# Will this change to a Trainium2 kernel pass its check?

The kernel runs 3 model parts in a row (loftr, citri, dsdec) on the 8 cores of one Trainium2 chip. It is written with Tile and Bass and kept as a source tree under src/, which a build step joins into one file. The check builds it, runs it in the instruction-level simulator with the race detector on, and compares the outputs with a reference. The source before the change passes.

## The change

~~~diff
--- a/src/citri/load.py
+++ b/src/citri/load.py
@@ -3,7 +3,9 @@
     a, ins = k.a, k.ins
     up, down = (ins[f"citri_w_{v}0"].rearrange("(b p) c -> p b c", p=128) for v in ("up", "down"))
     return [*((a.wup[:, 4 * i:4 * i + 4, :], up[:, 4 * i:4 * i + 4, :], ()) for i in range(2)), (a.wdown[:], down, ((k.pe, o),)),
-            (a.wsq[:], ins["citri_w_sq0"].rearrange("(b p) c -> p b c", p=128), ()), (a.wex[:], ins["citri_w_ex0"][:, :], ())]
+            (a.wsq[:], ins["citri_w_sq0"].rearrange("(b p) c -> p b c", p=128), ())]
+def excite(k):
+    return k.a.wex[:], k.ins["citri_w_ex0"][:, :], ()
 def vectors(k):
     consts.rows(k.nc.sync, k.small.taps, k.a.vr2, [k.ins["citri_taps0"]])
     consts.rows(k.nc.sync, k.small.citri, k.a.vr2b, [k.ins["citri_" + v] for v in ("g_a0", "b_a0", "b_up0", "b_down0", "b_sq0", "b_ex0", "ls0")])
--- a/src/citri/norm.py
+++ b/src/citri/norm.py
@@ -1,7 +1,7 @@
 from src.citri import conv
 from src.citri.config import ORDER, VEC
 from src.common import consts, norms
-def run(k, n, pe, wait, filled):
+def run(k, n, pe, wait, filled, more):
     nc, a = k.nc, k.a
     for i, (engine, copy, sem) in enumerate(((nc.scalar, nc.scalar.copy, k.act), (nc.vector, nc.vector.tensor_copy, k.dve), (nc.scalar, nc.scalar.copy, k.act))):
         engine.wait_ge(k.pe, pe - 2 + i)
@@ -19,7 +19,7 @@
                      [(a.c2[:, s, :], a.c2q[:, s, :], 2 * i + 2) for i, s in enumerate(spans)])
     n = filled(n)
     n = norms.deviation(k, n, a.ones10[:], 3, 128, [(a.c2q[:, b, :], n.act - 2 + b // 3) for b in range(8)], a.eps[:, 1:2], a.rs3[:])
-    consts.warm(k, 6, 18)
+    n = more(n)
     return norms.scale(k, n, a.c2, a.rs3[:], a.h3, 128, a.vc2, [VEC["g_a"] + b for b in ORDER])
 def bias(k, n):
     k.nc.vector.wait_ge(k.act, n.act)
--- a/src/citri/pair.py
+++ b/src/citri/pair.py
@@ -1,9 +1,9 @@
 from src.common import exchange
 from src.common.sections import solo
 HALF = 16
-def norm(k):
-    with solo(k, "pair", k.a.h3[:], k.a.h3p[:]):
-        exchange.to_partner(k, ((k.mark.h3, 1),), k.a.h3p[:], k.a.h3[:], k.pair.h3, k.pair.credit)
+def norm(k, more, *tensors):
+    with solo(k, "pair", k.a.h3[:], k.a.h3p[:], *tensors):
+        exchange.to_partner(k, ((k.mark.h3, 1),), k.a.h3p[:], k.a.h3[:], k.pair.h3, k.pair.credit, more)
         k.nc.gpsimd.nop().then_inc(k.mark.pair, 1)
     k.tc.no_sync_barrier()
 def parts(k, n):
--- a/src/citri/plan.py
+++ b/src/citri/plan.py
@@ -1,8 +1,8 @@
-WUP, WDOWN, WSQ, WEX = 11, 13, 14, 15
+WUP, WDOWN, WSQ, WEX = 5, 7, 8, 15
 DENSE = (
-    "ones10 vc2 diag wup wdown wsq wex vr3 vc3 csb cs turn ub mu2 c2 c2q rs3 gb2 hid2 pat rot wkv qs qpad whose "
+    "ones10 vc2 diag wup wdown wsq vr3 vc3 csb cs turn ub mu2 c2 c2q rs3 gb2 hid2 pat qs qpad whose "
 )
 PAIR = (
-    "ident brow pat y0o gb2 h3p psend vc2 wdown wsq ysb wuk wukT wq3 lat3 lat4 latT3 latT4 "
+    "ident brow pat y0o gb2 h3p psend vc2 wdown wsq ysb wukT lat3 latT3 rot wkv wex "
 )
 
--- a/src/citri/up.py
+++ b/src/citri/up.py
@@ -4,7 +4,7 @@
 from src.common import stream
 from src.common.gemm import block, product
 from src.common.ops import AF, OP
-def run(k, n, own, free=(), between=None):
+def run(k, n, own, dve=0, free=(), between=None):
     nc, a = k.nc, k.a
     x, j, width = (a.h3, 0, 129) if own else (a.h3p, 1, 128)
     if not own:
@@ -13,7 +13,7 @@
         out = a.f32(o % 4)
         if o >= 4 or not own:
             nc.tensor.wait_ge(k.act, n.act + o - 3 if o >= 4 else free[o])
-        ready = [[(k.dve, n.dve - 7 + i), stream.landed(k, WUP + b // 4)] if own and o == 0 else [] for i, b in enumerate(ORDER)]
+        ready = [[(k.dve, dve - 7 + i), stream.landed(k, WUP + b // 4)] if own and o == 0 else [] for i, b in enumerate(ORDER)]
         product(k, out[:, 0:width], ((block(a.wup, b, o), x[:, i, 0:width], *ready[i]) for i, b in enumerate(ORDER))).then_inc(k.pe, 1)
         if own:
             at = VEC["b_up"] + o
--- a/src/common/arena.py
+++ b/src/common/arena.py
@@ -54,9 +54,9 @@
 W3B = [(f"wuv{b}", [128, 2048], BF) for b in range(4)]
 W4 = [(f"latT{b}", [128, 4, 512], BF) for b in range(3)]
 DIAG = [("diag", [128, 8, 11, 128], BF)]
-DIAGB = [("wq3", [128, 16, 384], BF), ("wo3", [128, 16, 256], BF)]
-DIAGC = [("wdown3", [128, 24, 256], BF)]
-OWN = [*((f"latT{b}", [128, 4, 512], BF) for b in range(3, 6)), ("wsq", [128, 8, 128], BF), ("wex", [128, 1024], BF), *((f"lat{b}", [128, 4, 512], BF) for b in range(6)),
+DIAGB = [*((f"latT{b}", [128, 4, 512], BF) for b in range(3, 6)), ("wo3", [128, 16, 256], BF)]
+LATE = [("wdown3", [128, 24, 256], BF)]
+OWN = [("wq3", [128, 16, 384], BF), ("wsq", [128, 8, 128], BF), ("wex", [128, 1024], BF), *((f"lat{b}", [128, 4, 512], BF) for b in range(6)),
        ("rot", [128, 6, 4, 64], BF),
        ("wkv", [128, 16, 72], BF), ("wuk", [128, 4, 2, 128], BF), ("wukT", [128, 2, 512], BF)]
 def plan():
@@ -83,8 +83,8 @@
     f = put("w4", h, W4)
     g = put("diag", f, DIAG)
     put("diagb", f, DIAGB, g - f)
-    put("diagc", f, DIAGC, 12288)
     put("own", g, OWN)
+    put("late", g, LATE, 12288)
     return spots, marks
 class Arena:
     def __init__(self, nc):
--- a/src/common/exchange.py
+++ b/src/common/exchange.py
@@ -9,7 +9,7 @@
             cc.wait_inc(recv, inc, acquire=[dst])
         return cc.last_trigger
 GATHER = dict(repeat="R p f -> S p R f")
-def to_partner(k, ready, dst, src, there, credit=None):
+def to_partner(k, ready, dst, src, there, credit=None, more=None):
     pool = k.nc.gpsimd
     for arm in pool.switch_core_id(n=CHIP_ARMS):
         other = target(arm, arm.logical % 8 ^ 1)
@@ -19,4 +19,6 @@
         pool.remote_dma(dst, src, remote_sem=there, local_sem=k.sent.pair, **other)
         if credit:
             pool.remote_sem_update(remote_sem=credit, local_sem=k.sent.pair, **other)
+        if more:
+            more(arm)
 
--- a/src/dsdec/load.py
+++ b/src/dsdec/load.py
@@ -8,15 +8,14 @@
     return k.a.wuk[:], k.ins["dsdec_w_uk"].rearrange("(b p) h e -> p b h e", p=128), ()
 def rotary(k):
     return k.a.rot[:], k.ins["dsdec_rot_past"].rearrange("b (p j) c -> p b j c", p=128), ()
-def second(k, pe):
-    return [(k.a.wq3[:], k.ins["dsdec_w_q"].rearrange("(b p) c -> p b c", p=128), ((k.pe, pe),))]
+def queries(k):
+    return k.a.wq3[:], k.ins["dsdec_w_q"].rearrange("(b p) c -> p b c", p=128), ()
 def latent(k):
     k.nc.sync.dma_start(out=k.a.wkv[:], in_=k.ins["dsdec_w_kv"].rearrange("(b p) c -> p b c", p=128)).then_inc(k.small.latent, 16)
-def third(k, pe):
-    first, *rest = (values(k, b) for b in range(4))
-    return [(*first[:2], ((k.pe, pe),)), *rest, (k.a.wo3[:], k.ins["dsdec_w_o"].rearrange("(b p) c -> p b c", p=128), ())]
+def third(k):
+    return [*(cache(k, b) for b in range(4, 6)), *(values(k, b) for b in range(4))]
 def fourth(k):
-    return [columns_of(k, k.a.wgate, "gate"), columns_of(k, k.a.wupg, "up")]
+    return [(k.a.wo3[:], k.ins["dsdec_w_o"].rearrange("(b p) c -> p b c", p=128), ()), columns_of(k, k.a.wgate, "gate"), columns_of(k, k.a.wupg, "up")]
 def sixth(k):
     w = k.ins["dsdec_w_down"].rearrange("(r i) c -> i r c", r=8)
     t = k.a.wdown3[:].rearrange("p (r o) c -> p r o c", o=3)
--- a/src/dsdec/plan.py
+++ b/src/dsdec/plan.py
@@ -1,10 +1,10 @@
-LAT, WUK, ROT, WQ, WUV, WO, WGATE, WUP, WDOWN = (2, 3, 6, 7, 8, 9), 10, 16, 17, 18, 22, 23, 24, 25
+LAT, WUK, WQ, ROT, WUV, WO, WGATE, WUP, WDOWN = (4, 10, 11, 13, 16, 17), 9, 12, 14, 18, 22, 23, 24, 25
 GATE = (
-    "ident eps e2r sq sqb vc2 gl wex x3f x3 x3q xg vc3 r3 r3c ones10 wq3 wkv qn qr turn wukT rot rotT lat5 latT5 wuv0 wuv1 wuv2 wuv3 wo3 wdown hid2 precv yT y0o y1T "
+    "ident eps e2r sq sqb vc2 gl wex x3f x3 x3q xg vc3 r3 r3c ones10 wq3 wkv qn qr turn wukT rot rotT lat4 lat5 latT4 latT5 wuv0 wuv1 wuv2 wuv3 wdown hid2 precv yT y0o y1T "
 )
 ATTEND = (
     "ones5 ident eps qall qpad kvall latn lsq newg lrs vc3 krt turn latT0 latT1 latT2 latT3 latT4 latT5 rotT newT P smx sown snew dg PT whose pn PTn lat0 lat1 lat2 lat3 lat4 lat5 ctxT wuv0 wuv1 wuv2 "
-    "wuv3 wgate wupg fall "
+    "wuv3 wo3 wgate wupg fall "
 )
 PROJECT = (
     "ones5 wo3 mixall "
--- a/src/loftr/plan.py
+++ b/src/loftr/plan.py
@@ -1,9 +1,9 @@
-WQ, WO, WMUP, WMDOWN = 0, 1, 4, 5
+WQ, WO, WMUP, WMDOWN = range(4)
 STATE = (
     "ident ones5 ones10 ones11 e0 eps edge x vr1 vr1b brow vc1 xh st1 mv1 rs1 hT neg ek kk vv qT sn sd wk wv wq wo vr2 vr2b vc2 gl vr3 "
     "csb "
 )
 DENSE = (
-    "ident e0 eps edge lat0 lat1 lat2 lat3 lat4 lat5 latT0 latT1 latT2 sall sn sd qT neg mixT x brow wo x1b ones5 mu1 c1 c1q rs2 h2 gb1 vc1 wmup hid1 wmdown y0c y0o "
+    "ident e0 eps edge lat0 lat1 lat2 latT0 latT1 latT2 wuk wq3 sall sn sd qT neg mixT x brow wo x1b ones5 mu1 c1 c1q rs2 h2 gb1 vc1 wmup hid1 wmdown y0c y0o "
 )
 
--- a/src/schedule.py
+++ b/src/schedule.py
@@ -50,30 +50,31 @@
         n = norm2.bias(k, n)
         n = conv.diagonals(k, n, range(8))
         n = down.begin(k, n)
-        stream.run(k, plan3.LAT[0], [load3.cache(k, b) for b in range(2)])
-        stream.run(k, plan1.WMUP, load.weights(k, "w_mup", "w_mdown"))
-        stream.run(k, plan3.LAT[2], [*(load3.cache(k, b) for b in range(2, 6)), load3.keys(k)])
-        n = cache.latents(k, n, 0, ((1, 6, 0),))
-        consts.warm(k, 5, 16)
+        stream.run(k, plan1.WMUP, [*load.weights(k, "w_mup", "w_mdown"), load3.cache(k, 0)])
+        consts.warm(k, 5, 30)
         n = state.total(k, n)
         n = query.mix(k, n)
         n = o = oproj.run(k, n)
-        n = mlp.norm(k, n, *between(k, 1, (3, 4, 0, 0)))
+        n = mlp.norm(k, n, *between(k, 0, (3, 4, 0, 0)))
         n = mlp.up(k, n)
         n = vectors.turn(k, n)
         n = mlp.down(k, n)
         stream.run(k, plan2.WUP, load2.second(k, o.pe))
-        stream.run(k, plan3.ROT, [load3.rotary(k)])
+        stream.run(k, plan3.WUK, [load3.keys(k), *(load3.cache(k, b) for b in range(1, 3)), load3.queries(k)])
         down.bias(k)
-        load3.latent(k)
         n, ready = conv.edges(k, n)
         n = conv.run(k, n, ready, lambda n: out.copy(k, out.turn(k, n), n.pe + 1, k.mark.y0r))
         c = n.pe
         n = vectors.blank(k, n)
-        n = norm2.run(k, n, c, *between(k, 2, (4, 5, 0, 0)))
+        pe, banks = [], ((6, 7, 0, 0),)
+        def more(n):
+            pe.append(n.pe)
+            return cache.turned(k, n, 2, banks)
+        n = norm2.run(k, n, c, *between(k, 1, (4, 5, 0, 0)), more)
         k.nc.vector.wait_ge(k.dve, n.dve)
         k.nc.vector.nop().then_inc(k.mark.h3, 1)
-        n = u = up.run(k, n, True)
+        n, d = cache.copied(k, n, 2, banks, pe[0]), n.dve
+        n = u = up.run(k, n, True, d)
         close(k, n, "dense")
     k.tc.no_sync_barrier()
     return n, [u.act - 3 + b for b in range(4)]
@@ -81,10 +82,12 @@
     with section(k, "pair", "0123", plan2.PAIR, ("gate", 3, "e2s hid2 wup wgate psend", "4567")):
         n = vectors.pad(k, n, k.a.wgate)
         n = cache.keys(k, n, 4)
-        n = cache.latents(k, n, 3, ((6, 7, 0), (5, 4, 0)))
+        n = cache.latents(k, n, 3, ((6, 7, 0),))
         before = n.act
-        stream.run(k, plan3.WQ, load3.second(k, n.pe + 1))
-        n = up.run(k, n, False, free, down.rows(k, n, before))
+        stream.behind(k, 2)
+        stream.run(k, plan3.LAT[3], [load3.cache(k, 3), load3.rotary(k), load2.excite(k)])
+        load3.latent(k)
+        n = up.run(k, n, False, free=free, between=down.rows(k, n, before))
         n = n._replace(pe=n.pe + 1)
         n = gate.sums(k, n, k.mark.gate)
         m, act = n, n.act
@@ -96,7 +99,8 @@
 def third(k, n):
     a = k.a
     with section(k, "gate", "01234567", plan3.GATE, ("kvs", 1, "kvs"), ("qs", 2, "qs y1r")):
-        stream.run(k, plan3.WUV, load3.third(k, n.pe + 1))
+        stream.behind(k, 3)
+        stream.run(k, plan3.LAT[4], load3.third(k))
         n = down.own(k, n, range(6))
         consts.warm(k, 5, 16)
         n = gate.excite(k, n)
@@ -110,15 +114,16 @@
         k.nc.tensor.wait_ge(k.mark.qs, 2)
         n = g = down.gated(k, n, h.act)
         n = cache.rotary(k, n, (1, 2, 3))
-        n = cache.latents(k, n, 5, ((4, 0, 0),))
+        n = cache.latents(k, n, 4, ((4, 0, 0), (5, 7, 0)))
         n = out2.turn(k, n, g.dve, k.mark.y1r)
-        consts.warm(k, 5, 30)
+        k.nc.tensor.wait_ge(k.mark.y1r, 1)
+        consts.warm(k, 6, 30)
         close(k, n, "gate")
     return n
 def fourth(k, n):
     with section(k, "attend", "0123456", plan3.ATTEND, ("mixs", 1, "mixs")):
-        stream.behind(k, 2)
-        stream.run(k, plan3.WGATE, load3.fourth(k))
+        stream.behind(k, 4)
+        stream.run(k, plan3.WO, load3.fourth(k))
         t = latent.turn(k, n)
         n = p = scores.pack(k, t)
         n = final.blank(k, n)
@@ -155,17 +160,18 @@
     state.gather(k)
     stream.release(k)
     n, free = second(k, n)
-    pair.norm(k)
+    pair.norm(k, lambda arm: rows.arm_sends(k, arm, out.places(k, k.y0), k.far.y0, k.sent.y0), k.y0[:, :], a.y0r[:])
+    stream.release(k)
     n = half(k, n, free)
     gate.gather(k)
-    k.tc.no_sync_barrier()
+    stream.release(k)
     pair.parts(k, n)
     got = []
     query3.scatter(k, lambda: got.append(third(k, n)))
     (n,) = got
     stream.release(k)
-    with solo(k, "rows1", k.y0[:, :], k.y1[:, :], a.y0r[:], a.y1r[:]):
-        rows.send(k, (out.places(k, k.y0), k.far.y0, k.sent.y0, ()), (out2.places(k, k.y1), k.far.y1, k.sent.y1, ((k.mark.y1r, 1),)))
+    with solo(k, "rows1", k.y1[:, :], a.y1r[:]):
+        rows.send(k, (out2.places(k, k.y1), k.far.y1, k.sent.y1, ((k.mark.y1r, 1),)))
         k.nc.gpsimd.nop().then_inc(k.mark.rows1, 1)
     k.tc.no_sync_barrier()
     n = fourth(k, n)
@@ -185,7 +191,7 @@
     oproj3.gather_o(k)
     stream.release(k)
     with section(k, "mlp", "2356", plan3.MLP, ("hid3", 1, "hid3")):
-        stream.behind(k, 3)
+        stream.behind(k, 5)
         stream.run(k, plan3.WDOWN, load3.sixth(k))
         n = mlp3.norm(k, n)
         n = mlp3.gate(k, n, k.mark.hid3)
~~~

## Review

The diff makes src/schedule.py call cache.turned and cache.copied, adds more to norm2.run, and moves loads of stream.run behind further calls of stream.behind, with further calls of stream.release. This look, from those names in the diff, asks where these functions are defined, who calls them, and what stands at each stream.behind and stream.release.

~~~text
$ grep -rnE 'def (turned|copied|latents|between|behind|release|landed|run|arm_sends|places|solo|section|warm|close|keys|rotary)\b|stream\.(behind|release)|cache\.(turned|copied|latents)|mark\.y0r' src
src/citri/down.py:24:    def between(o):
src/citri/norm.py:4:def run(k, n, pe, wait, filled):
src/citri/conv.py:24:def run(k, n, ready, half):
src/citri/up.py:7:def run(k, n, own, free=(), between=None):
src/citri/out.py:10:def places(k, every):
src/schedule.py:38:def between(k, b, bank):
src/schedule.py:42:        return cache.turned(k, n, b, (bank,))
src/schedule.py:43:    return wait, lambda n: cache.copied(k, n, b, (bank,), before[0], alone=True)
src/schedule.py:47:        stream.behind(k, 1)
src/schedule.py:56:        n = cache.latents(k, n, 0, ((1, 6, 0),))
src/schedule.py:70:        n = conv.run(k, n, ready, lambda n: out.copy(k, out.turn(k, n), n.pe + 1, k.mark.y0r))
src/schedule.py:84:        n = cache.latents(k, n, 3, ((6, 7, 0), (5, 4, 0)))
src/schedule.py:113:        n = cache.latents(k, n, 5, ((4, 0, 0),))
src/schedule.py:120:        stream.behind(k, 2)
src/schedule.py:152:def run(k):
src/schedule.py:156:    stream.release(k)
src/schedule.py:166:    stream.release(k)
src/schedule.py:186:    stream.release(k)
src/schedule.py:188:        stream.behind(k, 3)
src/common/sections.py:2:def section(k, name, banks, names, *ready):
src/common/sections.py:5:def solo(k, mark, *tensors):
src/common/sections.py:7:def close(k, n, name):
src/common/stream.py:2:def run(k, first, loads):
src/common/stream.py:10:def landed(k, i):
src/common/stream.py:14:def release(k):
src/common/stream.py:18:def behind(k, i):
src/common/rows.py:8:def arm_sends(k, arm, places, far, sent, ready=()):
src/common/rows.py:22:def landed(k, every, far, count, own, mark):
src/common/consts.py:22:def warm(k, bank, count):
src/loftr/norm.py:40:def run(k, n):
src/loftr/out.py:15:def places(k, every):
src/loftr/oproj.py:4:def run(k, n):
src/dsdec/cache.py:4:def keys(k, n, bank):
src/dsdec/cache.py:11:def turned(k, n, first, banks):
src/dsdec/cache.py:20:def copied(k, n, first, banks, pe, alone=False):
src/dsdec/cache.py:29:def latents(k, n, first, banks):
src/dsdec/cache.py:32:def rotary(k, n, banks):
src/dsdec/load.py:7:def keys(k):
src/dsdec/load.py:9:def rotary(k):
~~~

The grep placed turned, copied and latents in src/dsdec/cache.py lines 11 to 29 and listed the stream calls, with three releases and three behind calls in src/schedule.py. This look, from the grep's hits, asks which banks, waits and landed indices the cache functions use.

~~~text
$ cat -n src/dsdec/cache.py | sed -n '1,50p'
1	from src.common import stream
2	from src.dsdec.plan import LAT, ROT, WUK
3	from src.common import transposes
4	def keys(k, n, bank):
5	    nc, a = k.nc, k.a
6	    stream.wait(nc.tensor, k, WUK)
7	    transposes.turn(k, bank, ((a.wuk[:, c, h, :], h * 512 + c * 128) for h in range(2) for c in range(4))).then_inc(k.pe, 1)
8	    nc.vector.wait_ge(k.pe, n.pe + 1)
9	    nc.vector.tensor_copy(a.wukT[:].rearrange("p h c -> p (h c)"), a.bf(bank)).then_inc(k.dve, 1)
10	    return n._replace(pe=n.pe + 1, dve=n.dve + 1)
11	def turned(k, n, first, banks):
12	    for i, (*pair, act, dve) in enumerate(banks):
13	        for h in range(2):
14	            k.nc.tensor.wait_ge(*((k.dve, dve) if h else (k.act, act)))
15	            if h == 0:
16	                stream.wait(k.nc.tensor, k, LAT[first + i])
17	            cols = [slice(128 * (2 * h + c), 128 * (2 * h + c) + 128) for c in range(2)]
18	            transposes.turn(k, pair[h], ((k.a.lat[first + i][:, j, cols[c]], c * 512 + j * 128) for c in range(2) for j in range(4))).then_inc(k.pe, 1)
19	    return n._replace(pe=n.pe + 2 * len(banks))
20	def copied(k, n, first, banks, pe, alone=False):
21	    nc = k.nc
22	    act, dve = (nc.scalar, nc.scalar.copy, k.act), (nc.vector, nc.vector.tensor_copy, k.dve)
23	    for i, (*pair, _, _) in enumerate(banks):
24	        for h, (engine, copy, sem) in enumerate((dve if alone else act, dve)):
25	            engine.wait_ge(k.pe, pe + 2 * i + h + 1)
26	            copy(k.a.latT[first + i][:, 2 * h:2 * h + 2, :].rearrange("p c s -> p (c s)"), k.a.bf(pair[h])).then_inc(sem, 1)
27	    m = len(banks)
28	    return n._replace(act=n.act + (0 if alone else m), dve=n.dve + (2 * m if alone else m))
29	def latents(k, n, first, banks):
30	    banks = [(x, y, n.act + left, n.dve + left) for x, y, left in banks]
31	    return copied(k, turned(k, n, first, banks), first, banks, n.pe)
32	def rotary(k, n, banks):
33	    nc, a = k.nc, k.a
34	    stream.wait(nc.tensor, k, ROT)
35	    for i in range(3):
36	        bank = a.bf(banks[i])
37	        transposes.turn(k, banks[i], ((a.rot[:, 2 * i + b, j, :], b * 512 + j * 128) for b in range(2) for j in range(4))).then_inc(k.pe, 1)
38	        engine, copy, sem = ((nc.scalar, nc.scalar.copy, k.act) if i == 1 else (nc.vector, nc.vector.tensor_copy, k.dve))
39	        engine.wait_ge(k.pe, n.pe + i + 1)
40	        copy(a.rotT[:, 2 * i:2 * i + 2, :].rearrange("p b s -> p (b s)"), bank[0:64, :]).then_inc(sem, 1)
41	    return n._replace(pe=n.pe + 3, act=n.act + 1, dve=n.dve + 2)
~~~

In src/dsdec/cache.py, copied lines 22 to 24 put one half on scalar and one on vector unless alone, turned line 14 waits for the given act and dve counts, and more passes zeros for banks 6 and 7. This look asks what order and sections surround the hunks of src/schedule.py.

~~~text
$ cat -n src/schedule.py | sed -n '30,109p'
30	        n = query.project(k, n)
31	        n = load2.taps(k, n)
32	        n = load2.columns(k, n)
33	        n = load.columns(k, n)
34	        n = consts.means(k, n)
35	        n = state.blank(k, n)
36	        close(k, n, "state")
37	    return n
38	def between(k, b, bank):
39	    before = []
40	    def wait(n):
41	        before.append(n.pe)
42	        return cache.turned(k, n, b, (bank,))
43	    return wait, lambda n: cache.copied(k, n, b, (bank,), before[0], alone=True)
44	def second(k, n):
45	    a = k.a
46	    with section(k, "dense", "0123", plan1.DENSE + plan2.DENSE, ("h3", 1, "wuk", "4567"), ("y0r", 3, "y0r h3")):
47	        stream.behind(k, 1)
48	        n = vectors.columns(k, n)
49	        n = mlp.bias(k, n)
50	        n = norm2.bias(k, n)
51	        n = conv.diagonals(k, n, range(8))
52	        n = down.begin(k, n)
53	        stream.run(k, plan3.LAT[0], [load3.cache(k, b) for b in range(2)])
54	        stream.run(k, plan1.WMUP, load.weights(k, "w_mup", "w_mdown"))
55	        stream.run(k, plan3.LAT[2], [*(load3.cache(k, b) for b in range(2, 6)), load3.keys(k)])
56	        n = cache.latents(k, n, 0, ((1, 6, 0),))
57	        consts.warm(k, 5, 16)
58	        n = state.total(k, n)
59	        n = query.mix(k, n)
60	        n = o = oproj.run(k, n)
61	        n = mlp.norm(k, n, *between(k, 1, (3, 4, 0, 0)))
62	        n = mlp.up(k, n)
63	        n = vectors.turn(k, n)
64	        n = mlp.down(k, n)
65	        stream.run(k, plan2.WUP, load2.second(k, o.pe))
66	        stream.run(k, plan3.ROT, [load3.rotary(k)])
67	        down.bias(k)
68	        load3.latent(k)
69	        n, ready = conv.edges(k, n)
70	        n = conv.run(k, n, ready, lambda n: out.copy(k, out.turn(k, n), n.pe + 1, k.mark.y0r))
71	        c = n.pe
72	        n = vectors.blank(k, n)
73	        n = norm2.run(k, n, c, *between(k, 2, (4, 5, 0, 0)))
74	        k.nc.vector.wait_ge(k.dve, n.dve)
75	        k.nc.vector.nop().then_inc(k.mark.h3, 1)
76	        n = u = up.run(k, n, True)
77	        close(k, n, "dense")
78	    k.tc.no_sync_barrier()
79	    return n, [u.act - 3 + b for b in range(4)]
80	def half(k, n, free):
81	    with section(k, "pair", "0123", plan2.PAIR, ("gate", 3, "e2s hid2 wup wgate psend", "4567")):
82	        n = vectors.pad(k, n, k.a.wgate)
83	        n = cache.keys(k, n, 4)
84	        n = cache.latents(k, n, 3, ((6, 7, 0), (5, 4, 0)))
85	        before = n.act
86	        stream.run(k, plan3.WQ, load3.second(k, n.pe + 1))
87	        n = up.run(k, n, False, free, down.rows(k, n, before))
88	        n = n._replace(pe=n.pe + 1)
89	        n = gate.sums(k, n, k.mark.gate)
90	        m, act = n, n.act
91	        n = down.partial(k, n, range(1), act)
92	        n = gate.squeeze(k, n, k.mark.gate)
93	        n = down.partial(k, n, range(1, 8), act)
94	        close(k, n, "pair")
95	    return n
96	def third(k, n):
97	    a = k.a
98	    with section(k, "gate", "01234567", plan3.GATE, ("kvs", 1, "kvs"), ("qs", 2, "qs y1r")):
99	        stream.run(k, plan3.WUV, load3.third(k, n.pe + 1))
100	        n = down.own(k, n, range(6))
101	        consts.warm(k, 5, 16)
102	        n = gate.excite(k, n)
103	        n = w = down.own(k, n, range(6, 8))
104	        consts.warm(k, 5, 20)
105	        n = gate.forward(k, n)
106	        n = f = query3.norm(k, n)
107	        n = h = down.scaled(k, n, w.pe)
108	        n = query3.project(k, n, f, k.mark.kvs)
109	        n = query3.absorb(k, n, k.mark.qs)
~~~

The diff requests banks 6 and 7 with zero waits inside norm2.run; the schedule lines show y0r copied inside conv.run, and a section tuple naming y0r with count 3; the order of the y0 sends is unknown. This look, from section and stream in the printed hits, asks where src/common defines the sections, the streams and arm_sends, and where it names the marks.

~~~text
$ grep -rnE 'mark\.(y0r|h3|pair)|def (section|solo|close|run|landed|release|behind|wait|arm_sends)\(|getattr|core_barrier|k\.landed|streamed|critical|then_inc\(mark|stream\[|y0r' src/common
src/common/arena.py:27:KEEP = [("y0c", [128, 4, 182], BF), ("y0o", [128, 4, 128], BF), ("y0r", [128, 2, 512], BF)]
src/common/arena.py:96:        self.lat, self.latT, self.wuv = ([getattr(self, f"{name}{b}") for b in range(count)] for name, count in (("lat", 6), ("latT", 6), ("wuv", 4)))
src/common/arena.py:97:        self.y2r = [getattr(self, f"y2r{q}") for q in range(4)]
src/common/arena.py:100:        return [getattr(self, n)[:] for n in names.split()] + [self.bank[int(b)][:] for b in banks]
src/common/sections.py:2:def section(k, name, banks, names, *ready):
src/common/sections.py:3:    done = {(getattr(k.fin, name), CLOSERS): k.a.pick(names, banks)} | {(getattr(k.mark, m), value): k.a.pick(*what) for m, value, *what in ready}
src/common/sections.py:4:    return k.tc.tile_critical(name=name, done=done)
src/common/sections.py:5:def solo(k, mark, *tensors):
src/common/sections.py:6:    return k.tc.tile_critical(name=mark, done={(getattr(k.mark, mark), 1): list(tensors)})
src/common/sections.py:7:def close(k, n, name):
src/common/sections.py:10:        engine.nop().then_inc(getattr(k.fin, name), 1)
src/common/stream.py:2:def run(k, first, loads):
src/common/stream.py:10:def landed(k, i):
src/common/stream.py:12:def wait(engine, k, i):
src/common/stream.py:14:def release(k):
src/common/stream.py:18:def behind(k, i):
src/common/rows.py:8:def arm_sends(k, arm, places, far, sent, ready=()):
src/common/rows.py:22:def landed(k, every, far, count, own, mark):
src/common/rows.py:27:    sp.nop().then_inc(mark, 1)
src/common/kernel.py:10:MARKS = "state gate kvs qs mixs os hid3 pair y0 y0r y1r h3 parts rows1 y1 out0 out1 out2 out3"
~~~

The schedule lines left open what the tuple with y0r and 3 makes the section do. This look, from the section and solo definitions at src/common/sections.py lines 2 and 5, asks who signals and who waits there, and which tensors each section hands over.

~~~text
$ cat -n src/common/sections.py | sed -n '1,30p'
1	CLOSERS = 4
2	def section(k, name, banks, names, *ready):
3	    done = {(getattr(k.fin, name), CLOSERS): k.a.pick(names, banks)} | {(getattr(k.mark, m), value): k.a.pick(*what) for m, value, *what in ready}
4	    return k.tc.tile_critical(name=name, done=done)
5	def solo(k, mark, *tensors):
6	    return k.tc.tile_critical(name=mark, done={(getattr(k.mark, mark), 1): list(tensors)})
7	def close(k, n, name):
8	    for engine, sem, count in ((k.nc.tensor, k.pe, n.pe), (k.nc.scalar, k.act, n.act), (k.nc.vector, k.dve, n.dve), (k.nc.gpsimd, k.pool, n.pool)):
9	        engine.wait_ge(sem, count)
10	        engine.nop().then_inc(getattr(k.fin, name), 1)
~~~

The sections file shows that a section passes tile_critical a done that maps marks with counts to tensors; in the printed schedule y0r 3 stands for y0r and h3, and h3 1 for wuk and banks 4 to 7. This look, from the diff's hunk in src/common/arena.py, asks which overlays hold wuv, wq3, wex, latT3 and wo3.

~~~text
$ cat -n src/common/arena.py | sed -n '24,101p'
24	    ("qT", [128, 4, 182], BF), ("mixT", [128, 4, 182], BF), ("x1b", [128, 4, 182], BF), ("c1", [128, 4, 182], BF), ("c1q", [128, 4, 182], BF),
25	    ("mu1", [128, 182], F32), ("rs2", [128, 182], F32), ("h2", [128, 4, 183], BF), ("gb1", [128, 8], F32), ("hid1", [128, 8, 182], BF),
26	]
27	KEEP = [("y0c", [128, 4, 182], BF), ("y0o", [128, 4, 128], BF), ("y0r", [128, 2, 512], BF)]
28	ACT2 = [
29	    ("ub", [128, 8, 128], BF), ("c2", [128, 8, 128], BF), ("c2q", [128, 8, 128], BF), ("mu2", [128, 128], F32), ("rs3", [128, 128], F32),
30	    ("h3", [128, 8, 129], BF), ("gb2", [128, 8], F32), ("h3p", [128, 8, 129], BF),
31	    ("hid2", [128, 8, 2, 132], BF), ("pat", [128, 14], BF), ("precv", [128, 8, 128], BF), ("yT", [128, 8, 128], BF), ("ysb", [128, 8], BF),
32	    ("e2s", [128, 121], BF), ("e2r", [128, 8, 121], BF), ("sq", [128, 4], F32), ("sqb", [128, 1], BF), ("gl", [128, 3, 8], F32),
33	    ("y1T", [128, 8, 128], BF), ("y1r", [128, 1024], BF),
34	]
35	ACT3 = [
36	    ("x3f", [128, 8, 48], F32), ("x3", [128, 8, 48], BF), ("x3q", [128, 8, 48], BF), ("xg", [128, 16, 48], BF), ("r3", [128, 48], F32), ("r3c", [48, 1], F32),
37	    ("qn", [128, 2, 48], BF), ("qr", [64, 2, 48], BF), ("qs", [128, 8, 10, 6], BF), ("qall", [128, 8, 10, 6], BF), ("qpad", [128, 5, 6, 32], BF),
38	    ("kvs", [48, 72], BF), ("kvall", [6, 8, 72], BF), ("latn", [6, 512], BF), ("lsq", [128, 24], BF), ("newg", [128, 4, 6], F32), ("lrs", [128, 6], F32), ("krt", [64, 6], BF),
39	    ("newT", [128, 5, 6], BF), ("P", [96, 2, 512], BF), ("smx", [96, 2, 6], F32), ("sown", [96, 2, 3], F32), ("snew", [96, 2], F32), ("dg", [96, 2, 96], BF), ("PT", [128, 2, 4, 96], BF), ("pn", [96, 2, 6], BF), ("PTn", [6, 2, 96], BF), ("ctxT", [128, 4, 96], BF),
40	    ("y2T", [128, 16, 48], BF), *((f"y2r{q}", [48, 512], BF) for q in range(4)), ("rotT", [64, 6, 512], BF),
41	]
42	PSEND = [("psend", [128, 8, 128], BF)]
43	ACT3B = [
44	    ("mixs", [128, 16, 6], BF), ("mixall", [128, 8, 96], BF), ("os", [128, 2, 48], BF), ("oall", [128, 8, 96], BF),
45	    ("xn", [128, 16, 48], F32), ("xnq", [128, 16, 48], BF), ("xg2", [128, 16, 48], BF), ("r4", [128, 48], F32),
46	    ("gt", [128, 3, 48], F32), ("tt", [128, 3, 48], F32), ("ut", [128, 3, 48], F32), ("hid3", [128, 3, 48], BF), ("fs", [128, 96], BF),
47	]
48	W1 = [("wk", [128, 4, 512], BF), ("wv", [128, 4, 512], BF), ("wq", [128, 4, 512], BF), ("wo", [128, 4, 512], BF)]
49	W1B = [("wdown", [128, 8, 1024], BF)]
50	W1C = [("wupg", [128, 16, 384], BF)]
51	W2 = [("wmup", [128, 4, 1024], BF), ("wmdown", [128, 8, 512], BF)]
52	W2B = [("wgate", [128, 16, 384], BF), ("hidall", [128, 8, 144], BF), ("fall", [128, 8, 96], BF)]
53	W3 = [("wup", [128, 8, 1024], BF)]
54	W3B = [(f"wuv{b}", [128, 2048], BF) for b in range(4)]
55	W4 = [(f"latT{b}", [128, 4, 512], BF) for b in range(3)]
56	DIAG = [("diag", [128, 8, 11, 128], BF)]
57	DIAGB = [("wq3", [128, 16, 384], BF), ("wo3", [128, 16, 256], BF)]
58	DIAGC = [("wdown3", [128, 24, 256], BF)]
59	OWN = [*((f"latT{b}", [128, 4, 512], BF) for b in range(3, 6)), ("wsq", [128, 8, 128], BF), ("wex", [128, 1024], BF), *((f"lat{b}", [128, 4, 512], BF) for b in range(6)),
60	       ("rot", [128, 6, 4, 64], BF),
61	       ("wkv", [128, 16, 72], BF), ("wuk", [128, 4, 2, 128], BF), ("wukT", [128, 2, 512], BF)]
62	def plan():
63	    spots, marks = {}, {}
64	    def put(mark, base, items, room=None):
65	        got, end = lay(base, *items)
66	        assert room is None or end <= base + room, (mark, end - base, room)
67	        spots.update(got)
68	        marks[mark] = end
69	        return end
70	    a = put("const", BASE, CONST)
71	    b = max(put("act1", a, ACT1), put("act3", a, ACT3))
72	    c = put("keep", b, KEEP)
73	    d = put("act2", c, ACT2)
74	    put("psend", spots["c2"][0], PSEND, 2048)
75	    put("act3b", c, ACT3B, 12832)
76	    e = put("w1", d, W1)
77	    put("w1b", d, W1B, e - d)
78	    put("w1c", d, W1C, e - d)
79	    f = put("w2", e, W2)
80	    put("w2b", e, W2B, f - e)
81	    h = put("w3", f, W3)
82	    put("w3b", f, W3B, h - f)
83	    f = put("w4", h, W4)
84	    g = put("diag", f, DIAG)
85	    put("diagb", f, DIAGB, g - f)
86	    put("diagc", f, DIAGC, 12288)
87	    put("own", g, OWN)
88	    return spots, marks
89	class Arena:
90	    def __init__(self, nc):
91	        spots, marks = plan()
92	        0 and print({k: v - BASE for k, v in marks.items()}, "room", END - BASE)
93	        self.slab = nc.alloc_sbuf_tensor("slab", [128, (END - BASE) // 2 - 64], BF)
94	        for name, (offset, shape, dtype) in spots.items():
95	            setattr(self, name, nc.alloc_sbuf_tensor_at(name, shape, dtype, offset=offset))
96	        self.lat, self.latT, self.wuv = ([getattr(self, f"{name}{b}") for b in range(count)] for name, count in (("lat", 6), ("latT", 6), ("wuv", 4)))
97	        self.y2r = [getattr(self, f"y2r{q}") for q in range(4)]
98	        self.bank = [nc.alloc_psum_tensor(f"bank{i}", [128, 512], F32) for i in range(BANKS)]
99	    def pick(self, names, banks=""):
100	        return [getattr(self, n)[:] for n in names.split()] + [self.bank[int(b)][:] for b in banks]
101	    def f32(self, i):
~~~

With the diff, in src/common/arena.py wuv lies over wup, latT3 to latT5 over diag, and no other listed item lies over wq3 except wdown3. Open hazards: banks 6 and 7 taken with zero waits, y0r sent earlier, wuv's lost PE wait, bank 7 in gate. From the out2.turn call in the diff: which banks and mark counts does it use?

~~~text
$ cat -n src/citri/out.py | sed -n '1,30p'
1	def turn(k, n, dve, mark):
2	    nc, a = k.nc, k.a
3	    for b in range(8):
4	        nc.tensor.wait_ge(k.dve, dve - 1 + b // 4)
5	        ins = nc.tensor.transpose(a.bf(6)[:, b * 128:b * 128 + 128], a.y1T[:, b, :], a.ident[:])
6	    ins.then_inc(k.pe, 1)
7	    nc.scalar.wait_ge(k.pe, n.pe + 1)
8	    nc.scalar.copy(a.y1r[:], a.bf(6)).then_inc(mark, 1)
9	    return n._replace(pe=n.pe + 1)
10	def places(k, every):
11	    return [[(every[96 + 116 * r:212 + 116 * r, :], k.a.y1r[0:116, :]), (every[12 * r:12 * r + 12, :], k.a.y1r[116:128, :])] for r in range(8)]
~~~

src/citri/out.py lines 3 to 8 show the y1 turn: PE fills bank 6 and scalar reads it, raising y1r once, so the new wait for y1r 1 before warming bank 6 holds. The grep also listed src/loftr/out.py with places at line 15, so this look asks which banks and engines carry the y0 copy and how y0r reaches 3.

~~~text
$ cat -n src/loftr/out.py | sed -n '1,30p'
1	from src.citri.config import OWN_IN
2	from src.common import transposes
3	C = (150, 32)
4	PIECES = ((OWN_IN[0], 3, 0, 0), (C, 4, 0, 0), (OWN_IN[1], 4, 512, 32))
5	def turn(k, n):
6	    for (first, m), bank, at, _ in PIECES:
7	        ins = transposes.turn(k, bank, ((k.a.y0c[:, b, first:first + m], at + b * 128) for b in range(4)))
8	    ins.then_inc(k.pe, 1)
9	    return n._replace(pe=n.pe + 1)
10	def copy(k, n, pe, mark):
11	    k.nc.vector.wait_ge(k.pe, pe)
12	    for i, ((_, m), bank, at, row) in enumerate(PIECES):
13	        k.nc.vector.tensor_copy(k.a.y0r[row:row + m, min(i, 1), :], k.a.bf(bank)[:m, at:at + 512]).then_inc(mark, 1)
14	    return n
15	def places(k, every):
16	    return [[(every[96 + 116 * r:212 + 116 * r, :], k.a.y0r[0:116, 0, :]), (every[12 * r:12 * r + 12, :], k.a.y0r[32:44, 1, :]),
17	               (every[1024 + 32 * r:1056 + 32 * r, :], k.a.y0r[0:32, 1, :])] for r in range(8)]
~~~

src/loftr/out.py shows vector copying y0r from banks 3 and 4 in three pieces, each raising y0r by one, so 3 means complete. Open: the arm for the moved sends, the release counts, and wuv over wup. From stream.release and stream.behind in the diff: who raises go, and who waits on sync?

~~~text
$ grep -rnE 'switch_core_id|arm\.logical|remote_dma|remote_sem|CHIP_ARMS|sync\.(wait_ge|nop|sem)|mark\.gate|(sent|far)\.y0|no_sync_barrier|def (gather|release|behind|sums|squeeze|send|arm_sends|target)|go\b|\.freed|places\[|arms?\(' src
src/citri/norm.py:11:    consts.warm(k, 2, 8)
src/citri/norm.py:16:    consts.warm(k, 6, 6)
src/citri/norm.py:22:    consts.warm(k, 6, 18)
src/citri/gate.py:8:def sums(k, n, mark):
src/citri/gate.py:18:def squeeze(k, n, mark):
src/citri/gate.py:27:def gather(k):
src/citri/pair.py:8:    k.tc.no_sync_barrier()
src/citri/pair.py:13:    k.tc.no_sync_barrier()
src/schedule.py:23:        consts.warm(k, 3, 60)
src/schedule.py:26:        consts.warm(k, 5, 12)
src/schedule.py:57:        consts.warm(k, 5, 16)
src/schedule.py:78:    k.tc.no_sync_barrier()
src/schedule.py:89:        n = gate.sums(k, n, k.mark.gate)
src/schedule.py:92:        n = gate.squeeze(k, n, k.mark.gate)
src/schedule.py:101:        consts.warm(k, 5, 16)
src/schedule.py:104:        consts.warm(k, 5, 20)
src/schedule.py:115:        consts.warm(k, 5, 30)
src/schedule.py:138:        consts.warm(k, 1, 16)
src/schedule.py:149:        consts.warm(k, 3, 24)
src/schedule.py:161:    k.tc.no_sync_barrier()
src/schedule.py:168:        rows.send(k, (out.places(k, k.y0), k.far.y0, k.sent.y0, ()), (out2.places(k, k.y1), k.far.y1, k.sent.y1, ((k.mark.y1r, 1),)))
src/schedule.py:170:    k.tc.no_sync_barrier()
src/schedule.py:174:        rows.landed(k, k.y0, k.far.y0, 3, (k.own.y0, 48), k.mark.y0)
src/schedule.py:183:        consts.warm(k, 3, 32)
src/schedule.py:192:        consts.warm(k, 6, 24)
src/schedule.py:200:        consts.warm(k, 1, 30)
src/common/cores.py:3:CHIP_ARMS = 128
src/common/cores.py:4:ARMS = [ArmIdentity(k, n=CHIP_ARMS) for k in range(CHIP_ARMS)]
src/common/cores.py:5:BY_CORE = {arm.logical: arm for arm in ARMS}
src/common/cores.py:6:def target(arm, rank):
src/common/cores.py:7:    pa = BY_CORE[arm.logical - arm.logical % 8 + rank].pa
src/common/cores.py:12:    (total,) = {sum(engines(BY_CORE[c + r]) for r in range(1, 8)) for c in range(0, CHIP_ARMS, 8)}
src/common/stream.py:14:def release(k):
src/common/stream.py:15:    k.tc.no_sync_barrier()
src/common/stream.py:16:    k.nc.gpsimd.nop().then_inc(k.go, 1)
src/common/stream.py:17:    k.tc.no_sync_barrier()
src/common/stream.py:18:def behind(k, i):
src/common/stream.py:19:    k.nc.sync.wait_ge(k.go, i)
src/common/rows.py:2:from src.common.cores import CHIP_ARMS, arrivals, engines, target
src/common/rows.py:5:        k.nc.sync.wait_ge(sem, value)
(70 lines in all)
~~~

src/common/stream.py lines 14 to 19 raise go from gpsimd in order and let sync wait for counts, so behind 1 to 5 match the five releases of the changed run; the gate mark's order was not shown. src/common/rows.py line 5 waits on sync, so this look asks who raises own.y0 and how arm_sends differs from send.

~~~text
$ cat -n src/common/rows.py | sed -n '1,32p'
1	from concourse import mybir
2	from src.common.cores import CHIP_ARMS, arrivals, engines, target
3	def keep(k, places, own, ready=()):
4	    for sem, value in ready:
5	        k.nc.sync.wait_ge(sem, value)
6	    for dst, src in places[0]:
7	        k.nc.sync.dma_start(out=dst, in_=src).then_inc(own, 16)
8	def arm_sends(k, arm, places, far, sent, ready=()):
9	    pool, rank = k.nc.gpsimd, arm.logical % 8
10	    if rank:
11	        for sem, value in ready:
12	            pool.wait_ge(sem, value)
13	        for dst, src in places[rank]:
14	            pool.remote_dma(dst, src, remote_sem=far, local_sem=sent, **target(arm, 0))
15	        pool.nop().then_inc(far, arrivals(len(places[rank])))
16	def send(k, *what, ends=()):
17	    for arm in k.nc.gpsimd.switch_core_id(n=CHIP_ARMS):
18	        for one in what:
19	            arm_sends(k, arm, *one)
20	        for sem, count in ends if arm.logical % 8 else ():
21	            k.nc.gpsimd.wait_ge(sem, engines(arm) * count)
22	def landed(k, every, far, count, own, mark):
23	    sp = k.nc.sync
24	    sp.clobber_nop([sp.lower_ap(every[:, :])])
25	    for sem, value in ((far, arrivals(count)), own):
26	        sp.wait_ge(sem, value)
27	    sp.nop().then_inc(mark, 1)
28	def store(k, every, out, send=None):
29	    store = k.nc.sync.dma_start(out=out, in_=every, cond=k.nc.sync.partition_id() == 0, max_dma_last_dim=512)
30	    if send:
31	        order = mybir.DependencyInfo(mybir.DependencyClass.Sync, mybir.DependencyReason.DATA)
32	        k.tc.add_manual_dep(store.ins, send.ins.name, order, reason="behind the send")
~~~

src/common/rows.py shows that keep on sync alone raises own in that file, while arm_sends issues the remote sends of an arm, so moving arm_sends leaves the own count alone; keep's caller was not shown. From the new banks 6 and 7 and the gate release ahead of wuv: which citri lines use those banks, and which raise the gate mark?

~~~text
$ grep -rnE '(bf|f32)\(|mark|bank|def |engine\.wait_ge|tensor\.wait_ge\(k\.(act|dve)' src/citri
src/citri/down.py:8:def begin(k, n):
src/citri/down.py:14:def bias(k):
src/citri/down.py:16:def rows(k, n, act):
src/citri/down.py:18:    out = [a.f32(BANK)[:, o * W:o * W + W] for o in range(8)]
src/citri/down.py:19:    def piece(i):
src/citri/down.py:20:        nc.tensor.wait_ge(k.act, act + i + 1)
src/citri/down.py:24:    def between(o):
src/citri/down.py:28:            nc.tensor.wait_ge(k.act, act)
src/citri/down.py:37:def partial(k, n, blocks, act):
src/citri/down.py:40:        out = a.f32(o % 4)[:, 0:128]
src/citri/down.py:42:            nc.tensor.wait_ge(k.act, act + o - 3)
src/citri/down.py:48:def own(k, n, blocks):
src/citri/down.py:50:        ins = product(k, k.a.f32(6 + o // 4)[:, o % 4 * 128:o % 4 * 128 + 128], ((block(k.a.wdown, i, o), k.a.hid2[:, i, 0, 0:128]) for i in range(8)))
src/citri/down.py:55:def scaled(k, n, pe):
src/citri/down.py:58:        k.nc.scalar.mul(k.a.yT[:, o, :], k.a.f32(6 + o // 4)[:, o % 4 * 128:o % 4 * 128 + 128], k.a.gl[:, 2, o:o + 1]).then_inc(k.act, 1)
src/citri/down.py:60:def gated(k, n, act):
src/citri/norm.py:4:def run(k, n, pe, wait, filled):
src/citri/norm.py:7:        engine.wait_ge(k.pe, pe - 2 + i)
src/citri/norm.py:12:    nc.tensor.wait_ge(k.act, n.act)
src/citri/norm.py:13:    nc.tensor.wait_ge(k.dve, n.dve)
src/citri/norm.py:24:def bias(k, n):
src/citri/gate.py:8:def sums(k, n, mark):
src/citri/gate.py:10:    y = a.f32(BANK)[:, 0:8 * W].rearrange("p (b j c) -> p b j c", b=8, j=2)
src/citri/gate.py:12:    nc.gpsimd.tensor_copy(a.e2s[:, X].rearrange("p (b c) -> p b c", b=4), a.y0o[:, :, NEXT]).then_inc(mark, 1)
src/citri/gate.py:16:    nc.vector.tensor_copy(a.e2s[:, ROWS].rearrange("p (b j c) -> p b j c", b=8, j=2), y[:, :, :, 0:6]).then_inc(mark, 1)
src/citri/gate.py:18:def squeeze(k, n, mark):
src/citri/gate.py:21:    nc.tensor.wait_ge(k.dve, n.dve)
src/citri/gate.py:22:    out = a.f32(4)[:, 0:1]
src/citri/gate.py:25:    nc.vector.tensor_copy(a.e2s[:, SQ:SQ + 1], out).then_inc(mark, 1)
src/citri/gate.py:27:def gather(k):
src/citri/gate.py:29:def excite(k, n):
src/citri/gate.py:39:    nc.tensor.wait_ge(k.act, n.act + 1)
src/citri/gate.py:41:        ins = nc.tensor.matmul(a.f32(4)[:, o:o + 1], a.wex[:, o * 128:o * 128 + 128], a.sqb[:], start=True, stop=True)
src/citri/gate.py:44:    nc.vector.tensor_tensor(a.gl[:, 1, :], a.f32(4)[:, 0:8], a.vc2[:, VEC["b_ex"]:VEC["b_ex"] + 8], OP.add).then_inc(k.dve, 1)
src/citri/gate.py:51:def forward(k, n):
src/citri/conv.py:5:def diagonals(k, n, blocks):
src/citri/conv.py:11:def edges(k, n):
src/citri/conv.py:16:        engine.wait_ge(*((k.act, n.act) if h else (k.dve, n.dve)))
src/citri/conv.py:24:def run(k, n, ready, half):
src/citri/conv.py:29:        out = a.f32(BANKS[s // 3])[:, (s % 3) * CONV_N:(s % 3 + 1) * CONV_N]
(62 lines in all)
~~~

The gate mark is raised at src/citri/gate.py lines 12, 16 and 25, the last after a PE wait, so it follows wup's reads; src/citri/norm.py lines 12 and 13 stop PE for act and dve before the new banks; the await was not shown. The diff drops wuk from PAIR though cache.keys reads it: does Tile demand that a tile_critical list every tensor?

~~~text
$ grep -rnE 'tile_critical|critical.*(assert|raise|must|done|undeclared|listed|access)|(assert|raise|must|[Ee]rror).*critical|done: |done\.items|done=' lib/concourse
(library or docs, not printed)
~~~

The grep in lib/concourse did not show whether tile_critical refuses an unlisted tensor. That point, gate.gather's own wait, keep's caller and the conv banks stay open. With these weighed, does the changed kernel pass the check?

## Verdict

1. Loads are reordered, lat2 is turned inside norm2, y0 is sent with h3, and overlays move.
2. Banks 6 and 7 (cache.py 14) have zero waits. PE waits for act and dve at norm.py 12-13 before them; y0r copies read banks 3 and 4. Conv's BANKS were not read; likely safe. After h3 1 frees them, latents(3) waits n.act and n.dve, which include copied's increments.
3. In gate, down.own fills banks 6 and 7; scaled reads them with counted act, which latents(4) awaits before bank 5 or 7. The y1r wait guards bank 6.
4. up.run gets d, taken before copied adds dve, so its h3 waits stay right.
5. y0r: vector writes it three times; the tuple that lists the tensors y0r and h3 requires y0r 3. arm_sends takes the same arguments; own is raised by keep, which the diff leaves alone. keep's caller is unread.
6. arena.py: latT3-5 replace wq3 over diag, whose PE reads precede the turns; wq3 shares only with late wdown3. wuv over wup lost its PE wait; behind(3) follows gate.gather, likely waiting for gate 3, which squeeze raises after up.
7. The go counts 1 to 5 match five releases; load indices match load order.
8. Heaviest risk: wuk is unlisted in PAIR. Its memory has no other user in OWN; whether Tile refuses this stays open, likely not. Expected: passes.

Forecast: passes.

## The check

~~~text
tile_stack_loftr_citri_dsdec.py: 49 modules, 1655 lines
Relative error of output 0 in the simulator: 2.717e-03
Relative error of output 1 in the simulator: 4.004e-03
Relative error of output 2 in the simulator: 4.576e-03
1 passed
~~~

## What the pass rests on

The check passed with errors up to 4.576e-03. In the change, a wait for y1r 1 stands before warming bank 6, which scalar reads at src/citri/out.py line 8. This look, from warm at src/common/consts.py line 22, asks whether warm writes its bank and whether it waits itself.

~~~text
$ cat -n src/common/consts.py | sed -n '15,35p'
15	    nc.gpsimd.wait_ge(k.pool, n.pool + 1)
16	    nc.gpsimd.affine_select(out=a.ident[:], in_=a.ident[:], compare_op=OP.not_equal, fill=1.0, base=0, pattern=[[-1, 128]], channel_multiplier=1).then_inc(k.pool, 1)
17	    return n._replace(dve=n.dve + 8, pool=n.pool + 2)
18	def means(k, n):
19	    for t, v in ((k.a.ones10[:], 1 / 1024), (k.a.ones11[:], 1 / 2048)):
20	        k.nc.vector.memset(t, v).then_inc(k.dve, 1)
21	    return n._replace(dve=n.dve + 2)
22	def warm(k, bank, count):
23	    for i in range(count):
24	        k.nc.tensor.matmul(k.a.f32(bank)[:, 0:128], k.a.ones5[:], k.a.ones5[:], start=True, stop=True)
25	def edges(k, engine, pid):
26	    table = np.ones((8, 128, 4), np.float32)
27	    own = np.zeros(256, np.float32)
28	    for first, count, before, after in ROWS:
29	        own[first + before:first + count - after] = 1
30	    table[:, :, 0], table[:, :, 1] = own[:128], own[128:]
31	    table[0, :, 2] = 0
32	    table[7, :, 3] = 0
33	    masks = k.nc.inline_tensor(table, name="masks")
34	    engine.dma_start(out=k.a.edge[:], in_=masks[bass.ds(pid, 1), :, :].rearrange("o p f -> (o p) f")).then_inc(k.small.edge, 16)
35	def rows(engine, sem, tile, vectors):
~~~

This look at the changed src/schedule.py, from the diff's hunk in third, asks what PE runs between the y1 turn and the close.

~~~text
$ cat -n src/schedule.py | sed -n '99,145p'
99	def third(k, n):
100	    a = k.a
101	    with section(k, "gate", "01234567", plan3.GATE, ("kvs", 1, "kvs"), ("qs", 2, "qs y1r")):
102	        stream.behind(k, 3)
103	        stream.run(k, plan3.LAT[4], load3.third(k))
104	        n = down.own(k, n, range(6))
105	        consts.warm(k, 5, 16)
106	        n = gate.excite(k, n)
107	        n = w = down.own(k, n, range(6, 8))
108	        consts.warm(k, 5, 20)
109	        n = gate.forward(k, n)
110	        n = f = query3.norm(k, n)
111	        n = h = down.scaled(k, n, w.pe)
112	        n = query3.project(k, n, f, k.mark.kvs)
113	        n = query3.absorb(k, n, k.mark.qs)
114	        k.nc.tensor.wait_ge(k.mark.qs, 2)
115	        n = g = down.gated(k, n, h.act)
116	        n = cache.rotary(k, n, (1, 2, 3))
117	        n = cache.latents(k, n, 4, ((4, 0, 0), (5, 7, 0)))
118	        n = out2.turn(k, n, g.dve, k.mark.y1r)
119	        k.nc.tensor.wait_ge(k.mark.y1r, 1)
120	        consts.warm(k, 6, 30)
121	        close(k, n, "gate")
122	    return n
123	def fourth(k, n):
124	    with section(k, "attend", "0123456", plan3.ATTEND, ("mixs", 1, "mixs")):
125	        stream.behind(k, 4)
126	        stream.run(k, plan3.WO, load3.fourth(k))
127	        t = latent.turn(k, n)
128	        n = p = scores.pack(k, t)
129	        n = final.blank(k, n)
130	        n = vectors.pad(k, n, k.a.wupg)
131	        n = g = latent.gains(k, n, t.pe)
132	        k.nc.tensor.wait_ge(k.act, p.act)
133	        k.nc.tensor.wait_ge(k.dve, p.dve)
134	        n = scores.past(k, n, 0, range(2))
135	        n = key = latent.sums(k, n)
136	        n = u = scores.past(k, n, 0, range(2, 5))
137	        n = weights.maximum(k, n, 0, u.pe)
138	        n = scores.new(k, n, key.dve)
139	        n = b = weights.bias(k, n, 0)
140	        n = e = weights.powers(k, n, 0, b.dve)
141	        n = v = scores.past(k, n, 1, range(5))
142	        n = latent.back(k, n, key.dve)
143	        consts.warm(k, 1, 16)
144	        n = f = weights.factors(k, n, 0, e.act)
145	        n = weights.maximum(k, n, 1, v.pe)
~~~

src/common/consts.py line 24 shows warm writing the first 128 float columns of its bank with no wait. src/schedule.py lines 118 to 120 turn y1 into bank 6, wait for y1r 1, then warm bank 6. Does the changed kernel fail once that wait alone is taken away?

The wait for y1r 1 at src/schedule.py line 119 guards bank 6. PE turns y1T into that bank, and scalar copies it to a.y1r at src/citri/out.py line 8, raising y1r once. The warm matmuls at line 120 overwrite the first 128 float columns of the same bank and wait for nothing themselves. Without line 119, PE may write bank 6 while scalar has yet to read it, so the kernel should fail with a data race between a matmul of consts.warm and the scalar copy.

~~~diff
--- a/src/schedule.py
+++ b/src/schedule.py
@@ -116,7 +116,6 @@
         n = cache.rotary(k, n, (1, 2, 3))
         n = cache.latents(k, n, 4, ((4, 0, 0), (5, 7, 0)))
         n = out2.turn(k, n, g.dve, k.mark.y1r)
-        k.nc.tensor.wait_ge(k.mark.y1r, 1)
         consts.warm(k, 6, 30)
         close(k, n, "gate")
     return n
~~~

The build should pass, and the simulator should stop with a race condition on bank 6 between the warm matmul on PE and the scalar copy into y1r, likely on all cores that run.

~~~text
tile_stack_loftr_citri_dsdec.py: 49 modules, 1654 lines
E   concourse.bass_interp.WorkerRaceCondition: Worker process crashed during simulation: 1 (exit code 1), 2 (exit code 1), 3 (exit code 1), 4 (exit code 1), 5 (exit code 1), 6 (exit code 1), 7 (exit code 1), 8 (exit code 1)
E   Worker 1 raised bass_rust.PsumBankConflict: PSUM bank conflict (core 0): Activation READ(bank6) and the earlier PE WRITE(bank6) both use PSUM bank 6, partitions 0-31, and nothing orders them: the earlier instruction is PE instruction #1099 and engine Activation is only synchronized with PE instructions through #1084. Two engines may not access one 2048-byte PSUM bank within the same 32-partition quadrant at the same time, reads included and whether or not their bytes overlap (here partitions 0-127 on PE and 0-127 on Activation): the bank is one single-ported RAM per partition and the hardware does not arbitrate. On trn2 the NEFF runs to completion and NRT reports TRAINIUM_NC_ERROR_TYPE_PSUM_COLLISION (NRT_EXEC_COMPLETED_WITH_ERR, code 1004), a colliding read can return corrupted data and a colliding Activation or DVE write is mostly dropped; measured for every pairing of a PE write, an Activation read or write and a DVE read or write in one block, clean across quadrants and across banks. Order the two with a semaphore wait, or put them on different banks. (neuron-cc's scheduler f
E   Prior Instruction I-3604 :  PE Matmult out=[dt.float32@bank6_set:[[512, 128], [1, 128]]] in=[dt.bfloat16@timed_kernel/ones5_95_set:[[128, 128], [1, 128]], dt.bfloat16@timed_kernel/ones5_95_set:[[128, 128], [1, 128]]] start_tensor_calc=True stop_tensor_calc=True tile_size=(128, 128) tile_position=(0, 0)  layer=timed_kernel
E   Current Instruction I-3589 : ACT TensorCopy wait:S[at_pe]>=93 out=[dt.bfloat16@timed_kernel/y1r_194_set:[[1024, 128], [1, 1024]]] in=[dt.bfloat16@bank6_set:[[1024, 128], [1, 1024]]]  update:S[mark_y1r]++1 layer=timed_kernel
E   Prior WRITE AP: PhysicalAccessPattern(ap=[[512, 128], [1, 128]], offset=0, dtype=dt.float32, dynamic_ap_info=None, memref='bank6', memsetref='bank6_set', shape_register=None, bass_ap=None)
E   Current READ AP: PhysicalAccessPattern(ap=[[1024, 128], [1, 1024]], offset=0, dtype=dt.bfloat16, dynamic_ap_info=None, memref='bank6', memsetref='bank6_set', shape_register=None, bass_ap=None)
E   Prior Instruction Traceback:
E     File "test_sim_stack_loftr_citri_dsdec.py", line 1161, in test_tile_stack_loftr_citri_dsdec
E       _rtest()
E     File "test_sim_stack_loftr_citri_dsdec.py", line 867, in test_tile_stack_loftr_citri_dsdec
E       _ret = tile_stack_loftr_citri_dsdec_kernel(tc, ins, outs)
E     File "src/main.py:9, in tile_stack_loftr_citri_dsdec_kernel
E       schedule__run(common_kernel__Kernel(tc, ins, outs))
E     File "src/schedule.py:169, in schedule__run
E       dsdec_query__scatter(k, lambda: got.append(schedule__third(k, n)))
E     File "src/dsdec/query.py:61, in dsdec_query__scatter
E       common_exchange__broadcast(k.tc, (k.a.kvall[:], k.a.kvs[:], dict(rearrange="R (S b) c -> S b R c")),
E     File "src/common/exchange.py:6, in common_exchange__broadcast
E       before()
E     File "src/schedule.py:169, in <lambda>
E       dsdec_query__scatter(k, lambda: got.append(schedule__third(k, n)))
E     File "src/schedule.py:119, in schedule__third
E       common_consts__warm(k, 6, 30)
E     File "src/common/consts.py:24, in common_consts__warm
E       k.nc.tensor.matmul(k.a.f32(bank)[:, 0:128], k.a.ones5[:], k.a.ones5[:], start=True, stop=True)
E   Current Instruction Traceback:
E     File "test_sim_stack_loftr_citri_dsdec.py", line 1161, in test_tile_stack_loftr_citri_dsdec
E       _rtest()
E     File "test_sim_stack_loftr_citri_dsdec.py", line 867, in test_tile_stack_loftr_citri_dsdec
E       _ret = tile_stack_loftr_citri_dsdec_kernel(tc, ins, outs)
E     File "src/main.py:9, in tile_stack_loftr_citri_dsdec_kernel
E       schedule__run(common_kernel__Kernel(tc, ins, outs))
E     File "src/schedule.py:169, in schedule__run
E       dsdec_query__scatter(k, lambda: got.append(schedule__third(k, n)))
E     File "src/dsdec/query.py:61, in dsdec_query__scatter
E       common_exchange__broadcast(k.tc, (k.a.kvall[:], k.a.kvs[:], dict(rearrange="R (S b) c -> S b R c")),
E     File "src/common/exchange.py:6, in common_exchange__broadcast
E       before()
E     File "src/schedule.py:169, in <lambda>
E       dsdec_query__scatter(k, lambda: got.append(schedule__third(k, n)))
...
E       n = citri_out__turn(k, n, g.dve, k.mark.y1r)
E     File "src/citri/out.py:8, in citri_out__turn
E       nc.scalar.copy(a.y1r[:], a.bf(6)).then_inc(mark, 1)
E   (The other workers' errors are in this exception's `raised`, and on stderr.)
1 failed
~~~

## Why

In src/schedule.py, third turns y1 into PSUM bank 6 on PE, and scalar copies that bank to y1r and raises mark y1r (src/citri/out.py lines 3 to 8). The change moves the warm matmuls that follow from bank 5 to bank 6 and makes PE wait for y1r 1 before them. With that wait the check passed; with it alone removed, worker 1 raised PsumBankConflict between a warm matmul and the scalar copy. The runs do not isolate the other parts: the new turns in banks 6 and 7, the moved y0 sends, the go counts and the overlays. In these runs, warming bank 6 after the y1 turn failed where nothing ordered the warm matmuls with scalar's read, and held with the y1r wait; the source before the change warmed bank 5 there and passed.

Read before the verdict: src/dsdec/cache.py:1-50, src/schedule.py:30-109, src/common/sections.py:1-30, src/common/arena.py:24-101, src/citri/out.py:1-30, src/loftr/out.py:1-30, src/common/rows.py:1-32.
